# Will this change to a Trainium2 kernel pass its check?

The kernel runs 3 model parts in a row (qformer, siglip, santa) on the 8 cores of one Trainium2 chip. It is written with Tile and Bass and kept as a source tree under src/, which a build step joins into one file. The check builds it, runs it in the instruction-level simulator with the race detector on, and compares the outputs with a reference. The source before the change passes.

## The change

~~~diff
--- a/src/common/norm.py
+++ b/src/common/norm.py
@@ -36,14 +36,10 @@
         return s.op("act", after, kit.act.activation, out, in_, ACT.Identity, bias=stats.nm, scale=stats.rs)
     call = s.engines[engine].tensor_scalar
     return s.op(engine, after, call, out, in_, stats.mv[:, 0:1], stats.rs, ALU.subtract, ALU.mult)
-def turn_wide(s, stats, root, wide, parts, bank, out):
-    rows, n = wide.shape
-    tiles, at, done = n // 128, 0, []
-    for part in parts:
-        width = part.shape[1]
-        done.append(normalize(s, "dve", stats, wide[:, at : at + width], part, [root]))
-        at += width
+def turn_once(s, stats, root, normed, part, bank, out):
+    rows, n = part.shape
+    tiles, done = n // 128, normalize(s, "dve", stats, normed, part, [root])
     turned = s.kit.bf16(bank)[:, : tiles * rows]
-    flipped = flips(s, [(turned[:, t * rows : (t + 1) * rows], wide[:, t::tiles]) for t in range(tiles)], done)
-    return copy(s, "dve", out[:, :], turned, [flipped])
+    moves = [(turned[:, t * rows : (t + 1) * rows], normed[:, t * 128 : (t + 1) * 128]) for t in range(tiles)]
+    return copy(s, "dve", out[:, :], turned, [flips(s, moves, [done])])
 
--- a/src/qformer/fold.py
+++ b/src/qformer/fold.py
@@ -1,5 +1,5 @@
 from src.common import rows as row_chunks
-from src.common.norm import finish_statistics, statistics, turn_wide
+from src.common.norm import finish_statistics, statistics, turn_once
 from src.qformer import config as c
 from src.qformer.close import CHUNKS
 def rows(s, plan, banks):
@@ -22,5 +22,5 @@
         seen = s.op("dve", [rows[i]], kit.dve.bn_stats, stats.st[:, 6 + 6 * i : 12 + 6 * i], plan.y0[:, at])
     again = s.op("dve", [seen], kit.dve.tensor_copy, stats.st[:, 0:6], stats.st[:, 6:12])
     root = finish_statistics(s, stats, eps, again)
-    return turn_wide(s, stats, root, plan.wide, (plan.y0[:, :], plan.y0[:, CHUNKS[0]]), bank, plan.xn0T)
+    return turn_once(s, stats, root, plan.wide[:, :], plan.y0[:, :], bank, plan.xn0T)
 
--- a/src/qformer/plan.py
+++ b/src/qformer/plan.py
@@ -57,7 +57,7 @@
                 "cq_b": bf(64, c.HALF),
             },
         ).values()
-        self.rows, self.wide = lay("act", {"rows0": ([32, c.DIM], F32), "wide0": bf(32, c.NEXT)}, at=12288).values()
+        self.rows, self.wide = lay("act", {"rows0": ([32, c.DIM], F32), "wide0": bf(32, c.DIM)}, at=12288).values()
         self.wire(kit)
         self.vectors(kit)
     def wire(self, kit):
@@ -71,8 +71,8 @@
                 "all2": bf(128, 8, c.COLS),
                 "part": bf(128, c.DIM),
                 "parts": bf(128, c.DIM),
-                "xn0T": bf(128, 32 * c.NEXT // 128),
-                "all_xn0T": bf(128, 8, 32 * c.NEXT // 128),
+                "xn0T": bf(128, 32 * c.TILES),
+                "all_xn0T": bf(128, 8, 32 * c.TILES),
                 "y0": bf(32, c.DIM),
                 "all_y0": bf(128, 2, c.DIM),
             },
--- a/src/santa/config.py
+++ b/src/santa/config.py
@@ -1,5 +1,6 @@
 DIM = 2048
 TILES = DIM // 128
+ONCE_TILES = 9
 ROWS = 96
 BLOCK = ROWS // 8
 HEADS = 16
--- a/src/santa/layer.py
+++ b/src/santa/layer.py
@@ -6,22 +6,21 @@
 ROWS = "R p n -> S p R n"
 def prepare(kit, plan):
     with section(kit, "santa_prepare") as s:
-        s.keep([s.op("pool", (), kit.pool.tensor_copy, plan.norm[:, :, :], plan.norm16[:, :, :])], plan.norm, plan.norm16)
         s.keep([project.join(s, plan)], plan.w, plan.w_kv)
         s.keep([s.op("pool", (), kit.pool.memset, plan.q[:, :, :], 0.0)], plan.q)
         distances(s, plan)
-def columns(kit, plan, wires, received):
+def columns(kit, plan, wires, pack, received):
     with section(kit, "santa_project") as s:
         turned = attention.turn_keys(s, plan, (2, 3, 4, 5), (0, 1, 6, 7))
         keys = attention.keep_keys(s, plan, turned, "act")
         pace(s, 6, 3)
         project.start(s, plan)
-        arrived = project.arrive(s, plan, received)
+        arrived = project.arrive(s, plan, pack, received)
         sent = project.project(s, plan, arrived)
         s.keep([sent], plan.sent)
         s.banks(keys, 0, 1, 6, 7)
         s.banks([sent], 2, 3)
-        s.rest(received, plan.hT, plan.w, plan.b, plan.k, plan.kT, plan.norm)
+        s.rest(received, plan.hT, plan.w, plan.b, plan.k, plan.kT, pack.cols)
         s.rest(kit.consts.eye, kit.consts.ones)
     wires.post("qkv", [scatter(plan.received[:, :, :], plan.sent[:, :], "R (S b) n -> S b R n")])
 def attend(kit, plan, wires):
--- a/src/santa/loads.py
+++ b/src/santa/loads.py
@@ -1,4 +1,4 @@
-from src.common.stream import by_rows, column, row
+from src.common.stream import by_rows, row
 from src.santa import config as c
 def source(kit, plan):
     ins = kit.ins
@@ -7,13 +7,12 @@
     pairs, rest = v[:, 0:256, :].rearrange("b (p j) e -> p b j e", j=2), v[:, 256:320, :].rearrange("b s e -> s b e")
     yield "v of santa", plan.v, [(plan.v[:, :, 0:2, :], pairs), (plan.v[0:64, :, 2, :], rest)]
     yield by_rows("w_o of santa", plan.w_o, ins["santa_w_o"])
-    blocks = lambda name: ins["santa_" + name].rearrange("(p k) n -> p k n", p=128)
-    yield "w_kv of santa", plan.w_kv, [(plan.w_kv[:, i, :, :], blocks(name)) for i, name in enumerate(("w_k", "w_v"))]
-    yield "w_q of santa", plan.w, [(plan.w[:, :, 0 : c.COLS], blocks("w_q"))]
-def late_vectors(kit, plan):
-    ins = kit.ins
-    for i, name in enumerate(("g_a", "b_a")):
-        yield column(plan.norm16, plan.norm16[:, i, :], ins["santa_" + name])
+    tiles = lambda name: ins["santa_" + name].rearrange("(k p) n -> p k n", p=128)
+    yield "w_kv of santa", plan.w_kv, [(plan.w_kv[:, i, :, :], tiles(name)) for i, name in enumerate(("w_k", "w_v"))]
+    yield "w_q of santa", plan.w, [(plan.w[:, :, 0 : c.COLS], tiles("w_q"))]
+def late_vectors(kit, pack):
+    for name in ("g_a", "b_a"):
+        yield from pack.load_flat(name + " of santa", kit.ins["santa_" + name])
 def rows(kit, plan):
     yield row(plan.b_o, kit.ins["santa_b_o"])
     for name, at in (("b_q", 0), ("b_k", c.COLS), ("b_v", c.COLS + c.THIN)):
--- a/src/santa/plan.py
+++ b/src/santa/plan.py
@@ -27,9 +27,8 @@
         }.items():
             setattr(self, name.removeprefix("t_"), tensor)
         rows = {"t_b": bf(1, c.COLS + 2 * c.THIN), "t_b_o": bf(1, c.COLS)}
-        rows |= {"t_norm16": bf(128, 2, c.TILES), "t_norm": ([128, 2, c.TILES], F32)}
         rows |= {"own": bf(2, 32), "own32": ([2, 32], F32)}
-        self.b, self.b_o, self.norm16, self.norm, self.own, self.own32 = lay("vec", rows, vec_at).values()
+        self.b, self.b_o, self.own, self.own32 = lay("vec", rows, vec_at).values()
         self.soft = Soft(kit, "sa", "vec", vec_at + 2048, 128, 2)
     def posts(self, before):
         return {
--- a/src/santa/project.py
+++ b/src/santa/project.py
@@ -6,14 +6,14 @@
 def join(s, plan):
     out = plan.w[:, :, c.COLS :].rearrange("p k (i n) -> p i k n", i=2)
     return s.op("pool", (), s.kit.pool.tensor_copy, out, plan.w_kv[:, :, :, :])
-def arrive(s, plan, received):
-    grouped = received[:, 0:6, :].rearrange("p R (k r) -> p k R r", k=c.TILES)
+def arrive(s, plan, pack, received):
+    grouped = received[:, 0:6, :].rearrange("p R (k r) -> p k R r", k=c.ONCE_TILES)
     marks = []
     for t in range(c.TILES):
+        out = plan.hT[:, t, :].rearrange("p (R r) -> p R r", r=16)
+        cols = pack.col("g_a of santa", t), pack.col("b_a of santa", t)
         engine = ("dve", "act")[t % 2 and t != 13]
-        out = plan.hT[:, t, :].rearrange("p (R r) -> p R r", r=16)
-        cols = plan.norm[:, 0, t : t + 1], plan.norm[:, 1, t : t + 1]
-        marks.append(affine_col(s, engine, out, grouped[:, t, :, :], *cols))
+        marks.append(affine_col(s, engine, out, grouped[:, t % c.ONCE_TILES, :, :], *cols))
     return marks
 def project(s, plan, arrived):
     out = s.kit.f32(2)[: c.ROWS, : c.COLS + 2 * c.THIN]
--- a/src/schedule.py
+++ b/src/schedule.py
@@ -32,7 +32,7 @@
         two = SiglipPlan(kit, one.end)
         three = SantaPlan(kit, two.end)
         loads = [*qformer_source(kit, one), *siglip_source(kit, two), *santa_source(kit, three)]
-        vectors = [*qformer_vectors(kit, one, two.pack), *siglip_vectors(kit, two), *santa_vectors(kit, three)]
+        vectors = [*qformer_vectors(kit, one, two.pack), *siglip_vectors(kit, two), *santa_vectors(kit, two.pack)]
         stream = Stream(kit, between(loads, vectors, "w_up"))
         wires = Exchange(kit, one.posts())
         start(kit, one, two, three)
@@ -44,7 +44,6 @@
         qformer.cross_attention(kit, one, wires, stream)
         plain([*siglip_rows(kit, two), *santa_rows(kit, three)], kit)
         qformer.feed_forward(kit, one, wires, stream, two.pack)
-        siglip.prepare(kit, two)
         qformer.hand_over(kit, one, wires, stream, thin_rows(kit, two))
         wires.close()
         wires = Exchange(kit, two.posts(one))
@@ -56,7 +55,7 @@
         santa.prepare(kit, three)
         wires.close()
         wires = Exchange(kit, three.posts(two))
-        santa.columns(kit, three, wires, two.all_xn3T)
+        santa.columns(kit, three, wires, two.pack, two.all_xn3T)
         siglip.rows_out(kit, two, wires)
         santa.attend(kit, three, wires)
         siglip.output(kit, two, wires)
--- a/src/siglip/attention.py
+++ b/src/siglip/attention.py
@@ -4,12 +4,12 @@
 DIMS = slice(0, c.HEAD)
 UNITS = [(h, i) for h in range(c.HEADS) for i in range(2)]
 def arrive(s, plan, received):
-    grouped = received[:, :, :].rearrange("p R (k t r) -> p k t R r", k=c.TILES, t=2)
+    grouped = received[:, :, :].rearrange("p R (k t r) -> p k t R r", k=c.ONCE_TILES, t=2)
     marks = []
     for t in range(c.TILES):
         out = plan.hT[:, t, :].rearrange("p (t R r) -> p t R r", t=2, r=16)
-        cols = plan.norm_a[:, 0, t : t + 1], plan.norm_a[:, 1, t : t + 1]
-        marks.append(affine_col(s, ("dve", "act")[t % 2], out, grouped[:, t, :, :, :], *cols))
+        cols = plan.pack.col("g_a", t), plan.pack.col("b_a", t)
+        marks.append(affine_col(s, ("dve", "act")[t % 2], out, grouped[:, t % c.ONCE_TILES, :, :, :], *cols))
     return marks
 def project(s, plan, arrived):
     kit, pack = s.kit, plan.pack
--- a/src/siglip/config.py
+++ b/src/siglip/config.py
@@ -11,8 +11,10 @@
 HIDDEN_TILES = 9
 SCALE = 0.11785113
 EPS = 1e-6
+ONCE_TILES = ONCE // 128
 PACKED = {
-    **dict.fromkeys(("g_m", "b_m", "b_up of siglip"), 9),
+    **dict.fromkeys(("g_a", "b_a", "g_m", "b_m", "b_up of siglip"), 9),
+    **dict.fromkeys(("g_a of santa", "b_a of santa"), 16),
     "b_q": 2,
     "b_k": 2,
     "b_v": 2,
--- a/src/siglip/fold.py
+++ b/src/siglip/fold.py
@@ -1,6 +1,6 @@
 from src.common import rows as row_chunks
 from src.common.matmul import copy
-from src.common.norm import finish_statistics, turn_wide
+from src.common.norm import finish_statistics, turn_once
 from src.siglip import config as c
 TWICE = 896
 def rows(s, plan, banks):
@@ -17,5 +17,5 @@
         seen = s.op("dve", rows[: i + 2], kit.dve.bn_stats, entry, chunk)
     again = s.op("dve", [seen], kit.dve.tensor_copy, st[:, 0:12], st[:, 12:24])
     root = finish_statistics(s, stats, eps, again)
-    return turn_wide(s, stats, root, plan.wide, (plan.y1[0:16, :], plan.y1[0:16, :TWICE]), bank, plan.xn3T)
+    return turn_once(s, stats, root, plan.wide[:, :], plan.y1[0:16, :], bank, plan.xn3T)
 
--- a/src/siglip/layer.py
+++ b/src/siglip/layer.py
@@ -5,10 +5,6 @@
 from src.santa import config as after
 from src.siglip import attention, close, fold, mlp
 from src.siglip import config as c
-def prepare(kit, plan):
-    with section(kit, "siglip_scalars") as s:
-        s.op("pool", (), kit.pool.tensor_copy, plan.norm_a[:, :, :], plan.norm_a16[:, :, :])
-        s.rest(plan.norm_a, plan.norm_a16)
 def attend(kit, plan, wires, stream, received):
     with section(kit, "siglip_attention") as s:
         pace(s, 9, 0)
@@ -25,7 +21,7 @@
         s.banks([exps[3]], 7, 0)
         s.keep(arrived[-2:], received)
         s.rest(plan.hT, plan.w_q, plan.w_k, plan.w_v, plan.q, plan.k, plan.v, plan.p, plan.pT)
-        s.rest(plan.norm_a, plan.pack.cols, *plan.soft.tensors)
+        s.rest(plan.pack.cols, *plan.soft.tensors)
         s.rest(kit.consts.eye)
     stream.batch("w_up of siglip", gate)
     thin = scatter(plan.all_b[:, :], plan.mix_b[:, :, :], "R i S n -> S (R i) n")
--- a/src/siglip/loads.py
+++ b/src/siglip/loads.py
@@ -1,9 +1,9 @@
-from src.common.stream import by_blocks, by_rows, column, row
+from src.common.stream import by_rows, row
 from src.siglip import config as c
 def source(kit, plan):
     ins = kit.ins
     for name in ("w_q", "w_k", "w_v"):
-        yield by_blocks(f"{name} of siglip", getattr(plan, name), ins["siglip_" + name])
+        yield by_rows(f"{name} of siglip", getattr(plan, name), ins["siglip_" + name])
     yield "w_o a of siglip", plan.w_o, mix_rows(plan.w_o, ins["siglip_w_o"], 0, 6)
     yield "w_o b of siglip", plan.w_o, mix_rows(plan.w_o, ins["siglip_w_o"], 6, 8)
     yield by_rows("w_up of siglip", plan.w_up, ins["siglip_w_up"])
@@ -21,9 +21,7 @@
     ins, pack = kit.ins, plan.pack
     for name in ("b_q", "b_k"):
         yield pack.load(name, ins["siglip_" + name].rearrange("(h d) -> h d", h=c.HEADS))
-    for i, name in enumerate(("g_a", "b_a")):
-        yield column(plan.norm_a16, plan.norm_a16[:, i, :], ins["siglip_" + name])
-    for name in ("b_v", "g_m", "b_m"):
+    for name in ("b_v", "g_a", "b_a", "g_m", "b_m"):
         yield from pack.load_flat(name, ins["siglip_" + name])
     yield from pack.load_flat("b_up of siglip", ins["siglip_b_up"])
 def rows(kit, plan):
--- a/src/siglip/plan.py
+++ b/src/siglip/plan.py
@@ -24,10 +24,10 @@
                 },
             ),
             **lay("kv", {"s_xn": bf(128, c.DIM), "hmT": bf(128, c.TILES, c.HALF), "s_hid": bf(128, c.HIDDEN_TILES, c.HALF)}),
-            **lay("row", {"x": bf(128, c.ONCE), "x1": bf(128, c.DIM), "wide": bf(16, 2048)}),
+            **lay("row", {"x": bf(128, c.ONCE), "x1": bf(128, c.DIM), "wide": bf(16, c.DIM)}),
             **lay("wire", {"s_mix_a": bf(128, 8, c.HALF), "s_mix_b": bf(c.THIN, 8, c.HALF), "s_all_a": bf(128, 8, c.HALF),
                            "s_all_b": bf(128, c.HALF), "s_part": bf(128, c.DIM), "s_parts": bf(128, c.DIM)}, at=22080),
-            **lay("wire", {"xn3T": bf(128, 256), "all_xn3T": bf(128, 8, 256), "x2_cols": bf(128, 256),
+            **lay("wire", {"xn3T": bf(128, 16 * c.TILES), "all_xn3T": bf(128, 8, 16 * c.TILES), "x2_cols": bf(128, 256),
                            "y1_wide": bf(16, 2048), "y1": bf(32, c.DIM)}),
         }.items():
             setattr(self, name.removeprefix("s_"), tensor)
@@ -35,9 +35,8 @@
         self.pack = Pack(kit, "pack", vec_at, c.PACKED)
         at = vec_at + Pack.size(sum(c.PACKED.values()))
         vectors = {"s_b_o": bf(1, c.DIM), "s_b_down": bf(1, c.DIM)}
-        vectors |= {"s_norm_a16": bf(128, 2, c.TILES), "s_norm_a": ([128, 2, c.TILES], F32)}
-        self.b_o, self.b_down, self.norm_a16, self.norm_a = lay("vec", vectors, at).values()
-        at += 2 * 2 * c.DIM + 64 + 96
+        self.b_o, self.b_down = lay("vec", vectors, at).values()
+        at += 2 * 2 * c.DIM
         self.soft = Soft(kit, "ss", "vec", at, 128, 4)
         self.stats = Stats(kit, "sn", "vec", at + Soft.size(4), 128, 6)
         self.end = at + Soft.size(4) + Stats.size(6)
~~~

## Review

The diff moves g_a and b_a of siglip and santa out of norm_a and norm into two.pack, and deletes siglip.prepare from schedule.py. Following the name Pack from the siglip/plan.py hunk: where is Pack defined, who loads into it, and who rests pack.cols?

~~~text
$ grep -rnE '[Pp]ack\b|PACKED|load_flat' src
src/schedule.py:35:        vectors = [*qformer_vectors(kit, one, two.pack), *siglip_vectors(kit, two), *santa_vectors(kit, three)]
src/schedule.py:46:        qformer.feed_forward(kit, one, wires, stream, two.pack)
src/schedule.py:82:        two.pack.clear(s)
src/common/vectors.py:3:class Pack:
src/common/vectors.py:19:    def load_flat(self, vector, src):
src/qformer/layer.py:133:def feed_forward(kit, plan, wires, stream, pack):
src/qformer/layer.py:139:        columns = scalars.second_close(s, plan, 5), pack.turn(s, 2, "dve")
src/qformer/layer.py:150:        hid = [mlp.up(s, plan, pack, 0, banks[0], normed), mlp.up(s, plan, pack, 1, banks[1])]
src/qformer/layer.py:153:            hid.append(mlp.up(s, plan, pack, m, banks[m]))
src/qformer/layer.py:163:        s.rest(pack.cols, plan.cols_c, *plan.stats.tensors, consts.eye, consts.power, consts.eye4, consts.ones, consts.ones4)
src/qformer/mlp.py:10:def up(s, plan, pack, m, bank, each=None):
src/qformer/mlp.py:13:    return s.op("act", [done], s.kit.act.activation, plan.hid[:, m, :], out, ACT.Gelu_apprx_tanh, bias=pack.col("b_up", m))
src/qformer/loads.py:20:def late_vectors(kit, plan, pack):
src/qformer/loads.py:22:    yield from pack.load_flat("b_up", ins["qformer_b_up"])
src/siglip/config.py:14:PACKED = {
src/siglip/layer.py:28:        s.rest(plan.norm_a, plan.pack.cols, *plan.soft.tensors)
src/siglip/layer.py:60:        s.rest(all_y0, plan.x, plan.b_o, plan.b_down, plan.pack.cols, *plan.stats.tensors)
src/siglip/mlp.py:13:    bias = plan.pack.col("b_up of siglip", m, slice(0, n))
src/siglip/close.py:39:            cols = plan.pack.col("g_m", 3 * i + t), plan.pack.col("b_m", 3 * i + t)
src/siglip/plan.py:4:from src.common.vectors import Pack
src/siglip/plan.py:35:        self.pack = Pack(kit, "pack", vec_at, c.PACKED)
src/siglip/plan.py:36:        at = vec_at + Pack.size(sum(c.PACKED.values()))
src/siglip/attention.py:15:    kit, pack = s.kit, plan.pack
src/siglip/attention.py:23:        q_out = add_col(s, "dve", plan.q[:, h, :], at, pack.col("b_q", h, DIMS), [q_done], c.SCALE)
src/siglip/attention.py:27:        k_out.append(add_col(s, engine, plan.k[:, h, :], k[h], pack.col("b_k", h, DIMS), [done]))
src/siglip/attention.py:63:    kit, pack, rows = s.kit, plan.pack, slice(0, c.THIN)
src/siglip/attention.py:65:    a = add_col(s, "dve", pair(plan.mix_a, 128), kit.f32(4)[:, 0:256], pack.col("b_v", 0), [mixed])
src/siglip/attention.py:66:    b = add_col(s, "act", pair(plan.mix_b, c.THIN), kit.f32(3)[rows, 0:256], pack.col("b_v", 1, rows), [mixed])
src/siglip/loads.py:21:    ins, pack = kit.ins, plan.pack
src/siglip/loads.py:23:        yield pack.load(name, ins["siglip_" + name].rearrange("(h d) -> h d", h=c.HEADS))
src/siglip/loads.py:27:        yield from pack.load_flat(name, ins["siglip_" + name])
src/siglip/loads.py:28:    yield from pack.load_flat("b_up of siglip", ins["siglip_b_up"])
~~~

The grep placed the class at src/common/vectors.py line 3, clear at schedule.py line 82, and the turn on bank 2 with dve at qformer/layer.py line 139. Reading the class: how are rows of the pack counted, how large is the tile, and does 128 rows limit the transpose now that four more entries are packed?

~~~text
$ cat -n src/common/vectors.py | sed -n '1,60p'
1	from src.common.arena import F32
2	from src.common.matmul import copy, flips
3	class Pack:
4	    def __init__(self, kit, name, at, rows):
5	        self.kit, self.row, n = kit, {}, 0
6	        for vector, count in rows.items():
7	            self.row[vector] = n
8	            n += count
9	        self.n = n
10	        self.rows = kit.place(f"{name}_rows", "vec", at, [n, 128])
11	        self.cols = kit.place(f"{name}_cols", "vec", at + 256, [128, n], F32)
12	    @staticmethod
13	    def size(rows):
14	        return 256 + (4 * rows + 31) // 32 * 32
15	    def load(self, vector, src, row=0, at=0):
16	        r = self.row[vector] + row
17	        rows, width = src.shape
18	        return self.rows, self.rows[r : r + rows, at : at + width], src
19	    def load_flat(self, vector, src):
20	        full = src.shape[0] // 128
21	        yield self.load(vector, src[: full * 128].rearrange("(a b) -> a b", b=128))
22	        if src.shape[0] % 128:
23	            yield self.load(vector, src[full * 128 :].unsqueeze(0), row=full)
24	    def clear(self, s):
25	        s.keep([s.op("pool", (), self.kit.pool.memset, self.rows[:, :], 0.0)], self.rows)
26	    def turn(self, s, bank, engine):
27	        turned = self.kit.bf16(bank)[:, : self.n]
28	        flipped = flips(s, [(turned, self.rows[:, :])])
29	        done = copy(s, engine, self.cols[:, :], turned, [flipped])
30	        s.keep([flipped], self.rows)
31	        s.keep([done], self.cols)
32	        return done
33	    def col(self, vector, k=0, parts=slice(0, 128)):
34	        c = self.row[vector] + k
35	        return self.cols[parts, c : c + 1]
~~~

load_flat gives one row per 128 entries and writes a remainder as a short last row, load takes the rows of its source as they are, clear zeroes rows, and turn transposes all rows once on the given bank. Reading schedule.py, which the diff changes: in what order do loads, clear, vectors, turn, siglip attend and santa columns stand, and can santa's vectors arrive after the turn?

~~~text
$ cat -n src/schedule.py | sed -n '1,80p'
1	from concourse import mybir
2	from concourse.bass import ds
3	from src.common.arena import Arena
4	from src.common.consts import Consts
5	from src.common.exchange import Exchange
6	from src.common.kit import Kit
7	from src.common.matmul import preload
8	from src.common.order import section
9	from src.common.stream import Stream, small
10	from src.qformer import layer as qformer
11	from src.qformer.loads import early_vectors
12	from src.qformer.loads import late_vectors as qformer_vectors
13	from src.qformer.loads import source as qformer_source
14	from src.qformer.plan import Plan as QformerPlan
15	from src.santa import layer as santa
16	from src.santa.loads import late_vectors as santa_vectors
17	from src.santa.loads import rows as santa_rows
18	from src.santa.loads import source as santa_source
19	from src.santa.plan import Plan as SantaPlan
20	from src.santa.plan import constants as santa_constants
21	from src.siglip import layer as siglip
22	from src.siglip.loads import late_vectors as siglip_vectors
23	from src.siglip.loads import rows as siglip_rows
24	from src.siglip.loads import source as siglip_source
25	from src.siglip.loads import thin_rows
26	from src.siglip.plan import Plan as SiglipPlan
27	def run(tc, ins, outs):
28	    with tc.nc.sbuf_tensor("slab", [128, Arena.total()], mybir.dt.uint8), tc.manual_schedule():
29	        kit = Kit(tc, ins, outs, tc.nc.sbuf_base - Arena.total())
30	        kit.consts = Consts(kit)
31	        one = QformerPlan(kit)
32	        two = SiglipPlan(kit, one.end)
33	        three = SantaPlan(kit, two.end)
34	        loads = [*qformer_source(kit, one), *siglip_source(kit, two), *santa_source(kit, three)]
35	        vectors = [*qformer_vectors(kit, one, two.pack), *siglip_vectors(kit, two), *santa_vectors(kit, three)]
36	        stream = Stream(kit, between(loads, vectors, "w_up"))
37	        wires = Exchange(kit, one.posts())
38	        start(kit, one, two, three)
39	        stream.batch("w_ck", flight=5)
40	        qformer.self_attention(kit, one, wires)
41	        qformer.source_rows(kit, one, stream)
42	        qformer.first_close(kit, one, wires, stream)
43	        qformer.cross_start(kit, one, wires, stream)
44	        qformer.cross_attention(kit, one, wires, stream)
45	        plain([*siglip_rows(kit, two), *santa_rows(kit, three)], kit)
46	        qformer.feed_forward(kit, one, wires, stream, two.pack)
47	        siglip.prepare(kit, two)
48	        qformer.hand_over(kit, one, wires, stream, thin_rows(kit, two))
49	        wires.close()
50	        wires = Exchange(kit, two.posts(one))
51	        qformer.rows_out(kit, one, wires)
52	        siglip.attend(kit, two, wires, stream, one.all_xn0T)
53	        qformer.output(kit, one, wires)
54	        siglip.feed_forward(kit, two, wires, stream, one.all_y0)
55	        siglip.hand_over(kit, two, wires, stream, three)
56	        santa.prepare(kit, three)
57	        wires.close()
58	        wires = Exchange(kit, three.posts(two))
59	        santa.columns(kit, three, wires, two.all_xn3T)
60	        siglip.rows_out(kit, two, wires)
61	        santa.attend(kit, three, wires)
62	        siglip.output(kit, two, wires)
63	        santa.finish(kit, three, wires, two.x2_cols)
64	        wires.close()
65	        santa.output(kit, three)
66	def between(loads, vectors, name):
67	    at = [load[0] for load in loads].index(name) + 1
68	    return [*loads[:at], ("vec2", None, vectors), *loads[at:]]
69	def plain(loads, kit):
70	    assert len(loads) == 6
71	    for _, dst, src in loads:
72	        kit.sp.dma_start(dst, src)
73	def start(kit, one, two, three):
74	    with section(kit, "start") as s:
75	        zeros = kit.consts.fill(s)
76	        kit.read_half("dve")
77	        read = s.op("dve", (), kit.dve.memset, three.own32[:, ds(kit.half["dve"], 1)], 0.0)
78	        for line, loads in zip(("vec0", "vec1"), early_vectors(kit, one)):
79	            small(s, line, "act", loads)
80	        built = kit.consts.build(s)
~~~

The late vectors of line 35 form one load named vec2 placed right after w_up, the early ones go out in start under vec0 and vec1, and start holds pack.clear at line 82. Following Stream and small from schedule.py into src/common/stream.py: how is vec2 issued and awaited, and how do by_rows and by_blocks lay the weights out?

~~~text
$ cat -n src/common/stream.py | sed -n '1,80p'
1	from src.common.order import RING, section
2	class Stream:
3	    def __init__(self, kit, loads):
4	        self.kit, self.todo, self.turn = kit, list(loads), 0
5	    def batch(self, until, gate=None, flight=RING):
6	        kit, started = self.kit, []
7	        with section(kit, "stream") as s:
8	            if gate is not None:
9	                kit.sp.wait_ge(kit.lines.gate, gate)
10	            name, vectors = None, {}
11	            while name != until:
12	                name, tensor, parts = self.todo.pop(0)
13	                if name.startswith("vec"):
14	                    vectors.setdefault(name, []).extend(t for t, _, _ in parts)
15	                    for _, dst, src in parts:
16	                        s.mark(name, kit.sp.dma_start(dst, src), 16)
17	                    continue
18	                marks = []
19	                for dst, src in parts:
20	                    line = f"load{self.turn % RING}"
21	                    self.turn += 1
22	                    if len(started) >= flight:
23	                        s.wait("sp", started[-flight])
24	                    started.append(s.mark(line, kit.sp.dma_start(dst, src), 16))
25	                    marks.append(started[-1])
26	                s.keep(marks, tensor)
27	            for line, tensors in vectors.items():
28	                s.keep([(line, s.count[line])], *unique(tensors))
29	def unique(tensors):
30	    return {id(tensor): tensor for tensor in tensors}.values()
31	def small(s, line, queue, loads):
32	    for _, dst, src in loads:
33	        mark = s.mark(line, s.engines[queue].dma_start(dst, src), 16)
34	    s.keep([mark], *unique(tensor for tensor, _, _ in loads))
35	def by_rows(name, tensor, src):
36	    return name, tensor, [(tensor[:, :, :], src.rearrange("(k p) n -> p k n", p=128))]
37	def by_blocks(name, tensor, src):
38	    return name, tensor, [(tensor[:, :, :], src.rearrange("(p k) n -> p k n", p=128))]
39	def column(tensor, dst, src):
40	    return tensor, dst, src.rearrange("(p k) -> p k", p=128)
41	def row(tensor, src, at=0):
42	    rows, n = tensor.shape[0], src.shape[0]
43	    src = src.unsqueeze(0)
44	    return tensor, tensor[:, at : at + n], src if rows == 1 else src.to_broadcast([rows, n])
~~~

stream.py showed vec2 as one semaphore line with 16 per DMA, its rows kept under the final count, and by_rows as tile-major, by_blocks as partition-major. The diff resizes placements in wire, row, act and vec. Which constants and region sizes do the configs and src/common/arena.py give?

~~~text
$ grep -rnE '^(DIM|NEXT|ONCE|TILES|HALF|COLS|THIN|CHUNKS|TWICE|RING|HIDDEN[A-Z_]*) ?=|^    "b_[a-z]+|"b_up": |"(wire|vec|act|row)"|vec_at|\.end\b' src
src/schedule.py:32:        two = SiglipPlan(kit, one.end)
src/schedule.py:33:        three = SantaPlan(kit, two.end)
src/schedule.py:79:            small(s, line, "act", loads)
src/common/norm.py:35:    if engine == "act":
src/common/norm.py:36:        return s.op("act", after, kit.act.activation, out, in_, ACT.Identity, bias=stats.nm, scale=stats.rs)
src/common/arena.py:5:    "vec": 26624,
src/common/arena.py:6:    "act": 21760,
src/common/arena.py:13:    "row": 11264,
src/common/arena.py:14:    "wire": 33792,
src/common/stream.py:13:                if name.startswith("vec"):
src/common/order.py:2:ENGINES = ("pe", "act", "dve", "pool")
src/common/order.py:3:RING = 8
src/common/order.py:16:        self.engines = {"pe": kit.pe, "act": kit.act, "dve": kit.dve, "pool": kit.pool, "sp": kit.sp}
src/common/vectors.py:10:        self.rows = kit.place(f"{name}_rows", "vec", at, [n, 128])
src/common/vectors.py:11:        self.cols = kit.place(f"{name}_cols", "vec", at + 256, [128, n], F32)
src/common/matmul.py:26:    if engine == "act":
src/common/matmul.py:27:        return s.op("act", after, s.kit.act.activation, out, in_, ACT.Identity, bias=col)
src/common/matmul.py:34:    mark = s.op("act", after, s.kit.act.activation, consts.spill[:, :], consts.zeros[:, 0:1], func)
src/common/matmul.py:64:    if engine == "act":
src/common/matmul.py:65:        return s.op("act", after, s.kit.act.activation, out, in_, ACT.Identity, bias=bias, scale=gain)
src/common/matmul.py:68:    if scale is not None and engine != "act":
src/common/matmul.py:70:    if engine == "act":
src/common/matmul.py:71:        return s.op("act", after, s.kit.act.activation, out, in_, ACT.Copy, scale=1.0 if scale is None else scale)
src/common/softmax.py:19:    return s.op("act", after, call, p, scores, ACT.Exp, bias=soft.nb[rows, cols], scale=scale, accum_out=soft.sm[rows, cols])
src/qformer/selfattn.py:31:    k_a_out = add_col(s, "act", plan.k_a[:, :], k_a, plan.cols_self[:, 2:3], [k_a_done])
src/qformer/selfattn.py:32:    k_b_out = add_col(s, "act", plan.k_b[:, :], k_b, plan.cols_self[LOW, 3:4], [k_b_done])
src/qformer/selfattn.py:54:    v_out = copy(s, "act", plan.v[:, 1, :], v_1[0], [v_1[1]])
src/qformer/selfattn.py:58:    banks, engines, turned = (4, 0, 5), ("dve", "dve", "act"), []
src/qformer/selfattn.py:84:        add_col(s, "act", out[:, 128:192], second, bias[:, 1:2], [marks[2]]),
src/qformer/cross.py:38:        marks.append(s.op("act", top, kit.act.activation, p, half, kit.ACT.Exp, **how))
src/qformer/config.py:1:DIM = 768
src/qformer/config.py:2:TILES = DIM // 128
src/qformer/config.py:3:NEXT = DIM + 384
src/qformer/config.py:4:HALF = 128
src/qformer/config.py:8:COLS = HEAD * HEADS
src/qformer/config.py:13:HIDDEN = 768
src/qformer/layer.py:15:        for engine in ("act", "dve"):
src/qformer/layer.py:37:        tiles = (0, 2, "act"), (1, 3, "dve"), (2, 4, "act"), (3, 0, "dve")
src/qformer/layer.py:53:        paired, keys = source.pair_weights(s, plan, 0, plan.w_ck, "act"), []
src/qformer/layer.py:82:        evacs = [source.values(s, plan, 0, 0, "act"), source.values(s, plan, 2, 1, "dve")]
(114 lines in all)
~~~

That grep gave qformer DIM 768 and NEXT 1152, vec 26624 bytes, wire 33792, row 11264, but its 40 lines did not reach siglip's config. Following section, s.rest and s.keep used around the hunks, src/common/order.py decides waits: what does keep replace, what does rest free, and may pack.cols be read by santa.columns after siglip rests it?

~~~text
$ cat -n src/common/order.py | sed -n '1,80p'
1	from contextlib import contextmanager
2	ENGINES = ("pe", "act", "dve", "pool")
3	RING = 8
4	VECTORS = 3
5	class Lines:
6	    def __init__(self, tc):
7	        names = [*ENGINES, *(f"load{k}" for k in range(RING)), *(f"vec{k}" for k in range(VECTORS))]
8	        self.semaphores = {name: tc.alloc_semaphore(name) for name in names}
9	        self.gate, self.opened = tc.alloc_semaphore("gate"), 0
10	def whole(tensor):
11	    return tensor[tuple(slice(None) for _ in tensor.shape)]
12	class Section:
13	    def __init__(self, kit, lines, done):
14	        self.kit, self.lines, self.done = kit, lines, done
15	        self.count, self.reached, self.first, self.fixed = {}, {}, None, {}
16	        self.engines = {"pe": kit.pe, "act": kit.act, "dve": kit.dve, "pool": kit.pool, "sp": kit.sp}
17	    def mark(self, line, ins, by=1):
18	        ins.then_inc(self.lines[line], by)
19	        self.count[line] = self.count.get(line, 0) + by
20	        self.first = self.first or (line, self.count[line])
21	        return line, self.count[line]
22	    def wait(self, engine, *marks):
23	        for mark in marks:
24	            line, n = mark
25	            if self.reached.get((engine, line), 0) < n:
26	                self.engines[engine].wait_ge(self.lines[line], n)
27	                self.reached[engine, line] = n
28	    def op(self, engine, after, call, *args, **kwargs):
29	        self.wait(engine, *after)
30	        return self.mark(engine, call(*args, **kwargs))
31	    def gate(self, *marks):
32	        self.wait("pool", *marks)
33	        lines = self.kit.lines
34	        self.kit.pool.nop().then_inc(lines.gate, 1)
35	        lines.opened += 1
36	        return lines.opened
37	    def keep(self, marks, *tensors):
38	        for t in tensors:
39	            if id(t) in self.kit.fixed:
40	                self.fixed[id(t)] = t
41	        for line, n in marks:
42	            more = [whole(t) for t in tensors if id(t) not in self.fixed]
43	            self.done.setdefault((self.lines[line], n), []).extend(more)
44	    def rest(self, *tensors):
45	        self.keep([*self.count.items()], *tensors)
46	    def banks(self, marks, *numbers):
47	        self.keep(marks, *(self.kit.arena.banks[k] for k in numbers))
48	@contextmanager
49	def section(kit, name):
50	    done = {}
51	    with kit.tc.tile_critical(name=name, done=done):
52	        s = Section(kit, kit.lines.semaphores, done)
53	        yield s
54	        s.rest()
55	        if s.fixed:
56	            line, n = s.first
57	            done.setdefault((s.lines[line], n), []).extend(whole(t) for t in s.fixed.values())
~~~

order.py showed that keep lists tensors under a semaphore count for tile_critical, and that rest uses the counts reached when it is called, so repeated rests look permissible. From qformer's feed_forward, which the diff leaves alone and which calls pack.turn on bank 2 at line 139: which waits and which readers surround the turn, when is vec2 issued, and what uses bank 2 next?

~~~text
$ cat -n src/qformer/layer.py | sed -n '105,184p'
105	        exps = [cross.exponentials(s, plan, 1, SCORES, ())]
106	        first = cross.turn(s, plan, 0, 2, cross.spread(s, plan, 0, ()))
107	        warm(s, 2, 4)
108	        tops = cross.peaks(s, plan, 2, SCORES, scored)
109	        turned = [first("act")]
110	        exps.append(cross.exponentials(s, plan, 2, SCORES, [tops]))
111	        second = cross.turn(s, plan, 1, 3, cross.spread(s, plan, 1, exps[0]))
112	        turned.append(second("dve"))
113	        warm(s, 3, 4)
114	        marks = [cross.mix(s, plan, CROSS_MIX, h, turned[h]) for h in range(2)]
115	        third = cross.turn(s, plan, 2, 4, cross.spread(s, plan, 2, exps[1]))
116	        warm(s, 1, 7)
117	        turned.append(third("dve"))
118	        marks.append(cross.mix(s, plan, CROSS_MIX, 2, turned[2]))
119	        mixed = selfattn.finish_mix(s, CROSS_MIX, marks, plan.cols_a[:, 16:18], plan.mix2)
120	        s.keep(mixed, plan.mix2)
121	        s.banks([mixed[0]], 5)
122	        s.banks([mixed[1]], 6)
123	        s.banks([exps[1][1], marks[2]], 0, 1, 7)
124	        s.banks([turned[0]], 2)
125	        s.banks([turned[1]], 3)
126	        s.banks([turned[2]], 4)
127	        s.keep([scored[1]], plan.cq_b, plan.ck_b)
128	        s.keep([marks[2]], plan.cv, plan.cpT)
129	        s.rest(plan.cp, plan.cols_a)
130	        s.rest(*plan.soft.tensors, kit.consts.eye)
131	    stream.batch("w_down", gate)
132	    wires.post("mix2", [gather(plan.all2[:, :, :], plan.mix2[:, :], ROWS)])
133	def feed_forward(kit, plan, wires, stream, pack):
134	    consts, rows, sums, banks = kit.consts, (0, 1), (4, 7), (5, 6, 0, 1, 2, 3)
135	    stream.batch("w_v of siglip", kit.lines.opened + 1)
136	    with section(kit, "feed_forward") as s:
137	        preload(s, kit.ACT.Gelu_apprx_tanh)
138	        close.residual_turned(s, rows, plan.b_co, plan.x1T)
139	        columns = scalars.second_close(s, plan, 5), pack.turn(s, 2, "dve")
140	        mlp.start(s, plan, sums)
141	        touch(s, 3, plan.w_co[:, 5, 0:384])
142	        picked = close.pick(s, plan, plan.all2)
143	        s.keep(picked, plan.all2)
144	        s.gate(picked[0])
145	        projected = close.project(s, plan, rows, plan.mixT, plan.w_co, picked)
146	        gate = s.gate(projected[1])
147	        s.keep(projected, plan.w_co)
148	        s.wait("pe", *columns)
149	        normed = close.norm(s, plan, rows, (2, 3), projected, plan.x2T, plan.cols_c, lambda: pace(s, 7, 5))
150	        hid = [mlp.up(s, plan, pack, 0, banks[0], normed), mlp.up(s, plan, pack, 1, banks[1])]
151	        mlp.residual(s, plan, sums)
152	        for m in range(2, 6):
153	            hid.append(mlp.up(s, plan, pack, m, banks[m]))
154	            mlp.down(s, plan, m - 2, sums, hid[m - 2])
155	        mlp.down(s, plan, 4, sums, hid[4])
156	        summed = mlp.down(s, plan, 5, sums, hid[5])
157	        out = mlp.finish(s, plan, sums, summed)
158	        s.keep(out, plan.part)
159	        s.banks([out[0]], 4)
160	        s.banks([out[1]], 7)
161	        s.banks([hid[5]], 5, 6, 0, 1, 3)
162	        s.rest(plan.x1T, plan.x2T, plan.mixT, plan.xn, plan.w_up, plan.w_down, plan.hid, plan.b_co, plan.b_down)
163	        s.rest(pack.cols, plan.cols_c, *plan.stats.tensors, consts.eye, consts.power, consts.eye4, consts.ones, consts.ones4)
164	        s.banks([hid[5]], 2)
165	        pace(s, 8, 5)
166	    stream.batch("w_o a of siglip", gate)
167	    wires.post("parts", [scatter(plan.parts[:, :], plan.part[:, :], "R (S r) n -> S (R r) n")])
168	def hand_over(kit, plan, wires, stream, thin):
169	    consts = kit.consts
170	    with section(kit, "fold") as s:
171	        preload(s, kit.ACT.Exp)
172	        small(s, "vec1", "act", thin)
173	        summed, rows = fold.rows(s, plan, (5, 6))
174	        gate = s.gate(summed[0])
175	        s.keep(summed[1:], plan.parts)
176	        pace(s, 13, 1)
177	        done = fold.hand_over(s, plan, 0, after.EPS, rows)
178	        s.keep(rows, plan.y0)
179	        s.keep([done], plan.xn0T)
180	        s.banks([done], 0, 5, 6)
181	        s.rest(plan.rows, plan.wide, plan.y0, plan.g_m, plan.b_m, *plan.stats.tensors[:4])
182	        s.rest(consts.fold, consts.eye, consts.power)
183	    stream.batch("w_o b of siglip", gate)
184	    wires.post("xn0", [gather(plan.all_xn0T[:, :, :], plan.xn0T[:, :], ROWS)])
~~~

The turn stands in feed_forward, after the w_down batch at line 131, and bank 2 is kept only to hid[5]; vec2 precedes it in the queue, as line 68 places it after w_up. Hazards named: pack rows above 128 or vec overflow, wire tiles moved onto live ones, posts with old widths. Where does siglip/plan.py place and post its tiles?

~~~text
$ cat -n src/siglip/plan.py | sed -n '1,75p'
1	from src.common.arena import BF16, F32
2	from src.common.norm import Stats
3	from src.common.softmax import Soft
4	from src.common.vectors import Pack
5	from src.siglip import config as c
6	class Plan:
7	    def __init__(self, kit, vec_at):
8	        bf = lambda *shape: (list(shape), BF16)
9	        lay = kit.line_up
10	        for name, tensor in {
11	            **lay("a4", {f"w_{n}": bf(128, c.TILES, c.COLS) for n in "qkv"}),
12	            **lay("a2", {"s_w_o": bf(128, c.TILES, c.DIM)}),
13	            **lay("a1", {"s_w_up": bf(128, c.TILES, c.HIDDEN)}),
14	            **lay("a0", {"s_w_down": bf(128, c.HIDDEN_TILES, c.DIM)}),
15	            **lay(
16	                "act",
17	                {
18	                    "hT": bf(128, c.TILES, c.POSITIONS),
19	                    "s_q": bf(c.HEAD, c.HEADS, c.POSITIONS),
20	                    "s_k": bf(c.HEAD, c.HEADS, c.POSITIONS),
21	                    "s_v": bf(128, 2, 3 * c.HEAD),
22	                    "s_p": bf(128, 4, c.POSITIONS),
23	                    "s_pT": bf(128, c.HEADS, 2, c.POSITIONS),
24	                },
25	            ),
26	            **lay("kv", {"s_xn": bf(128, c.DIM), "hmT": bf(128, c.TILES, c.HALF), "s_hid": bf(128, c.HIDDEN_TILES, c.HALF)}),
27	            **lay("row", {"x": bf(128, c.ONCE), "x1": bf(128, c.DIM), "wide": bf(16, 2048)}),
28	            **lay("wire", {"s_mix_a": bf(128, 8, c.HALF), "s_mix_b": bf(c.THIN, 8, c.HALF), "s_all_a": bf(128, 8, c.HALF),
29	                           "s_all_b": bf(128, c.HALF), "s_part": bf(128, c.DIM), "s_parts": bf(128, c.DIM)}, at=22080),
30	            **lay("wire", {"xn3T": bf(128, 256), "all_xn3T": bf(128, 8, 256), "x2_cols": bf(128, 256),
31	                           "y1_wide": bf(16, 2048), "y1": bf(32, c.DIM)}),
32	        }.items():
33	            setattr(self, name.removeprefix("s_"), tensor)
34	        self.all_y1 = kit.nc.dram_tensor("all_y1", [2, 8, 16, c.DIM], BF16)
35	        self.pack = Pack(kit, "pack", vec_at, c.PACKED)
36	        at = vec_at + Pack.size(sum(c.PACKED.values()))
37	        vectors = {"s_b_o": bf(1, c.DIM), "s_b_down": bf(1, c.DIM)}
38	        vectors |= {"s_norm_a16": bf(128, 2, c.TILES), "s_norm_a": ([128, 2, c.TILES], F32)}
39	        self.b_o, self.b_down, self.norm_a16, self.norm_a = lay("vec", vectors, at).values()
40	        at += 2 * 2 * c.DIM + 64 + 96
41	        self.soft = Soft(kit, "ss", "vec", at, 128, 4)
42	        self.stats = Stats(kit, "sn", "vec", at + Soft.size(4), 128, 6)
43	        self.end = at + Soft.size(4) + Stats.size(6)
44	    def posts(self, before):
45	        return {
46	            "y0": [before.all_y0[:, :, :]],
47	            "mix3": [self.all_a[:, :, :], self.all_b[:, :]],
48	            "parts3": [self.parts[:, :]],
49	            "xn3": [self.all_xn3T[:, :, :]],
50	            "cols3": [self.x2_cols[:, :]],
51	        }
~~~

siglip/plan.py showed posts that take whole tiles, so widths follow the tiles; the first wire group starts at 22080 and the second at 0, shrinking from xn3T onward. Santa shares wire and vec: do santa/plan.py lines give tiles that now meet live siglip ones, and where does the softmax lie after two.end?

~~~text
$ cat -n src/santa/plan.py | sed -n '1,60p'
1	from src.common.arena import BF16, F32
2	from src.common.softmax import Soft
3	from src.santa import config as c
4	class Plan:
5	    def __init__(self, kit, vec_at):
6	        bf = lambda *shape: (list(shape), BF16)
7	        lay = kit.line_up
8	        for name, tensor in {
9	            **lay("a4", {"t_w": bf(128, c.TILES, c.COLS + 2 * c.THIN)}),
10	            **lay("a2", {"w_kv": bf(128, 2, c.TILES, c.THIN)}),
11	            **lay("a3", {"t_k": bf(128, 6, 5, 128), "t_v": bf(128, c.BLOCK, 3, 128)}),
12	            **lay("act", {"t_kT": bf(128, c.BLOCK, c.KEYS), "t_w_o": bf(128, c.TILES, c.COLS)}),
13	            **lay("kv", {"t_hT": bf(128, c.TILES, c.ROWS), "t_q": bf(128, c.BLOCK, 32), "k_row": bf(c.BLOCK, 128)}),
14	            **lay("row", {"t_p": bf(128, 2, c.KEYS), "t_pT": bf(128, 3, c.BLOCK * c.HEADS), "far": bf(2, 6, c.KEYS)}),
15	            **lay(
16	                "wire",
17	                {
18	                    "t_sent": bf(c.ROWS, c.COLS + 2 * c.THIN),
19	                    "received": bf(c.BLOCK, 8, c.COLS + 2 * c.THIN),
20	                    "t_mix": bf(128, c.HEADS * c.BLOCK),
21	                    "t_all_mix": bf(128, 8, c.HEADS * c.BLOCK),
22	                    "t_y2": bf(c.ROWS, c.COLS),
23	                },
24	                at=22080,
25	            ),
26	            **lay("out", {"t_all_y2": bf(c.ROWS, 8, c.COLS)}),
27	        }.items():
28	            setattr(self, name.removeprefix("t_"), tensor)
29	        rows = {"t_b": bf(1, c.COLS + 2 * c.THIN), "t_b_o": bf(1, c.COLS)}
30	        rows |= {"t_norm16": bf(128, 2, c.TILES), "t_norm": ([128, 2, c.TILES], F32)}
31	        rows |= {"own": bf(2, 32), "own32": ([2, 32], F32)}
32	        self.b, self.b_o, self.norm16, self.norm, self.own, self.own32 = lay("vec", rows, vec_at).values()
33	        self.soft = Soft(kit, "sa", "vec", vec_at + 2048, 128, 2)
34	    def posts(self, before):
35	        return {
36	            "y1": [before.all_y1[:, :, :, :]],
37	            "qkv": [self.received[:, :, :]],
38	            "mix": [self.all_mix[:, :, :]],
39	            "y2": [self.all_y2[:, :, :]],
40	        }
41	def constants(s, plan):
42	    pool = s.kit.pool
43	    own = plan.own32[:, :].rearrange("p (j g) -> p j g", j=2)
44	    blank = s.op("pool", (), pool.memset, own, 0.0)
45	    select = {"out": own, "in_": own, "compare_op": s.kit.ALU.not_equal, "fill": 1.0, "base": 0}
46	    made = s.op("pool", [blank], pool.affine_select, **select, pattern=[[-1, 2], [0, 16]], channel_multiplier=1)
47	    done = s.op("pool", [made], pool.tensor_copy, plan.own[:, :], plan.own32[:, :])
48	    s.keep([done], plan.own, plan.own32)
49	def distances(s, plan):
50	    pool, new = s.kit.pool, plan.far[:, :, c.PAST :]
51	    s.op("pool", (), pool.memset, plan.far[:, :, : c.PAST], 0.0)
52	    blank = s.op("pool", (), pool.memset, new, c.FAR)
53	    select = {"out": new, "in_": new, "compare_op": s.kit.ALU.not_equal, "fill": 0.0, "base": 0}
54	    select |= {"pattern": [[2, 6], [-1, c.BLOCK]], "channel_multiplier": 1}
55	    s.keep([s.op("pool", [blank], pool.affine_select, **select)], plan.far)
~~~

santa/plan.py gave row, act and wire tiles beside those that shrink or move, its wire group starting at 22080, and softmax at vec_at + 2048. From the siglip/config.py hunk: what are all PACKED entries and constants there, and what does the siglip fold use besides wide?

~~~text
$ grep -rnE '^[A-Z_]+ = |^    ("b_|\*\*)|y1_wide|plan\.wide|norm_a|x2_cols' src/siglip
src/siglip/config.py:1:DIM = 1152
src/siglip/config.py:2:TILES = DIM // 128
src/siglip/config.py:3:ONCE = 768
src/siglip/config.py:4:HALF = 128
src/siglip/config.py:5:POSITIONS = 256
src/siglip/config.py:6:HEAD = 72
src/siglip/config.py:7:HEADS = 2
src/siglip/config.py:8:COLS = HEAD * HEADS
src/siglip/config.py:9:THIN = COLS - 128
src/siglip/config.py:10:HIDDEN = 1076
src/siglip/config.py:11:HIDDEN_TILES = 9
src/siglip/config.py:12:SCALE = 0.11785113
src/siglip/config.py:13:EPS = 1e-6
src/siglip/config.py:14:PACKED = {
src/siglip/config.py:15:    **dict.fromkeys(("g_m", "b_m", "b_up of siglip"), 9),
src/siglip/config.py:16:    "b_q": 2,
src/siglip/config.py:17:    "b_k": 2,
src/siglip/config.py:18:    "b_v": 2,
src/siglip/config.py:19:    "b_up": 6,
src/siglip/layer.py:10:        s.op("pool", (), kit.pool.tensor_copy, plan.norm_a[:, :, :], plan.norm_a16[:, :, :])
src/siglip/layer.py:11:        s.rest(plan.norm_a, plan.norm_a16)
src/siglip/layer.py:28:        s.rest(plan.norm_a, plan.pack.cols, *plan.soft.tensors)
src/siglip/layer.py:79:        s.rest(plan.y1, plan.wide, next_plan.k, next_plan.kT, *plan.stats.tensors[:4])
src/siglip/layer.py:84:        s.keep([fold.widen(s, plan)], plan.y1_wide, plan.y1)
src/siglip/layer.py:85:    wires.post("cols3", [scatter(plan.x2_cols[:, :], plan.y1_wide[:, :], "R r (S n) -> S (R r) n")])
src/siglip/close.py:6:CHUNKS = rows.cuts(3)
src/siglip/plan.py:30:            **lay("wire", {"xn3T": bf(128, 256), "all_xn3T": bf(128, 8, 256), "x2_cols": bf(128, 256),
src/siglip/plan.py:31:                           "y1_wide": bf(16, 2048), "y1": bf(32, c.DIM)}),
src/siglip/plan.py:38:        vectors |= {"s_norm_a16": bf(128, 2, c.TILES), "s_norm_a": ([128, 2, c.TILES], F32)}
src/siglip/plan.py:39:        self.b_o, self.b_down, self.norm_a16, self.norm_a = lay("vec", vectors, at).values()
src/siglip/plan.py:50:            "cols3": [self.x2_cols[:, :]],
src/siglip/fold.py:5:TWICE = 896
src/siglip/fold.py:10:    copy(s, "pool", plan.y1_wide[:, : c.DIM], plan.y1[0:16, :])
src/siglip/fold.py:11:    return copy(s, "pool", plan.y1_wide[:, c.DIM :], plan.y1[0:16, :TWICE])
src/siglip/fold.py:20:    return turn_wide(s, stats, root, plan.wide, (plan.y1[0:16, :], plan.y1[0:16, :TWICE]), bank, plan.xn3T)
src/siglip/attention.py:4:DIMS = slice(0, c.HEAD)
src/siglip/attention.py:5:UNITS = [(h, i) for h in range(c.HEADS) for i in range(2)]
src/siglip/attention.py:11:        cols = plan.norm_a[:, 0, t : t + 1], plan.norm_a[:, 1, t : t + 1]
src/siglip/loads.py:25:        yield column(plan.norm_a16, plan.norm_a16[:, i, :], ins["siglip_" + name])
~~~

The config gives 27 + 2 + 2 + 2 + 6 = 39 rows before and 39 + 2*9 + 2*16 = 89 after, below 128; cols grow from 160 to 384 bytes and 160 bytes of norm_a16 and norm_a leave. The fold uses y1_wide separately from wide. From the qformer/plan.py hunk: where does one.end stand, and where do xn0T, y0 and all_y0 move within wire?

~~~text
$ cat -n src/qformer/plan.py | sed -n '40,119p'
40	                "w_co": bf(128, c.TILES, c.DIM),
41	            },
42	        ).values()
43	        self.w_up, self.w_down = lay("a3", {"w_up": bf(128, c.TILES, c.HIDDEN), "w_down": bf(128, c.TILES, c.DIM)}).values()
44	        self.ck_a, self.ck_b, self.cv = lay(
45	            "kv", {"ck_a": bf(128, 2, c.OWN), "ck_b": bf(64, 2, c.OWN), "cv": bf(128, 8, c.COLS)}
46	        ).values()
47	        self.w_cq, self.mixT, self.xn, self.x1T, self.x2T, self.hid, self.cq_a, self.cq_b = lay(
48	            "row",
49	            {
50	                "w_cq": bf(128, c.TILES, c.COLS),
51	                "mixT": bf(128, c.TILES, c.HALF),
52	                "xn": bf(128, c.DIM),
53	                "x1T": bf(128, c.TILES, c.HALF),
54	                "x2T": bf(128, c.TILES, c.HALF),
55	                "hid": bf(128, c.TILES, c.HALF),
56	                "cq_a": bf(128, c.HALF),
57	                "cq_b": bf(64, c.HALF),
58	            },
59	        ).values()
60	        self.rows, self.wide = lay("act", {"rows0": ([32, c.DIM], F32), "wide0": bf(32, c.NEXT)}, at=12288).values()
61	        self.wire(kit)
62	        self.vectors(kit)
63	    def wire(self, kit):
64	        bf = lambda *shape: (list(shape), BF16)
65	        placed = kit.line_up(
66	            "wire",
67	            {
68	                "mix1": bf(128, c.COLS),
69	                "all1": bf(128, 8, c.COLS),
70	                "mix2": bf(128, c.COLS),
71	                "all2": bf(128, 8, c.COLS),
72	                "part": bf(128, c.DIM),
73	                "parts": bf(128, c.DIM),
74	                "xn0T": bf(128, 32 * c.NEXT // 128),
75	                "all_xn0T": bf(128, 8, 32 * c.NEXT // 128),
76	                "y0": bf(32, c.DIM),
77	                "all_y0": bf(128, 2, c.DIM),
78	            },
79	        )
80	        for name, tensor in placed.items():
81	            setattr(self, name, tensor)
82	    def posts(self):
83	        return {
84	            "keys a": [self.ck_a[:, 1, :]],
85	            "keys b": [self.ck_b[:, 1, :]],
86	            "values": [self.cv[:, 4:8, :]],
87	            "mix1": [self.all1[:, :, :]],
88	            "mix2": [self.all2[:, :, :]],
89	            "parts": [self.parts[:, :]],
90	            "xn0": [self.all_xn0T[:, :, :]],
91	        }
92	    def vectors(self, kit):
93	        row = lambda n: ([1, n], BF16)
94	        items = {name: row(c.COLS) for name in ("b_q", "b_k", "b_v", "b_cq", "b_ck", "b_cv")}
95	        items |= {name: row(c.DIM) for name in ("b_o", "b_co", "b_down", "g_a", "b_a", "g_c", "b_c")}
96	        items |= {f"cols_{name}": ([128, n], F32) for name, n in (("self", 6), ("a", 18), ("c", 12))}
97	        items |= dict.fromkeys(("g_m", "b_m"), ([32, c.DIM], BF16))
98	        at = 0
99	        for name, tensor in kit.line_up("vec", items, at).items():
100	            setattr(self, name, tensor)
101	        at = 6 * 384 + 7 * 2 * c.DIM + 3 * 32 + 2 * 64 + 2 * 2 * c.DIM
102	        self.soft = Soft(kit, "qs", "vec", at, 128, 12)
103	        self.stats = Stats(kit, "qn", "vec", at + Soft.size(12), 128, 3)
104	        self.end = at + Soft.size(12) + Stats.size(3)
~~~

qformer/plan.py gave xn0T at 9984 and all_y0 ending at 18048 after the change, below 22080; the vec formula before softmax and statistics gives 16352, so the exact vec end is still open. From the diff's removed names: is any caller of turn_wide, column, norm16 or prepare left, and what sizes do Soft and Stats return?

~~~text
$ grep -rnE 'turn_wide|norm16|norm_a\b|plan\.norm\b|\.prepare\(|column\(|by_blocks|def (size|flips|line_up|place)|return .*// 32|return [0-9]+ (\+|\*)|return .*\* (rows|n|heads|chunks|groups)$|transpose|assert' src
src/schedule.py:47:        siglip.prepare(kit, two)
src/schedule.py:56:        santa.prepare(kit, three)
src/schedule.py:70:    assert len(loads) == 6
src/common/norm.py:12:    def size(chunks):
src/common/norm.py:13:        return (24 * chunks + 31) // 32 * 32 + 128
src/common/norm.py:39:def turn_wide(s, stats, root, wide, parts, bank, out):
src/common/arena.py:29:    def place(self, name, zone, at, shape, dtype=BF16):
src/common/arena.py:34:        assert at % 32 == 0 and at + need <= size, (name, zone, at, need, size)
src/common/arena.py:36:    def line_up(self, zone, items, at=0):
src/common/stream.py:37:def by_blocks(name, tensor, src):
src/common/stream.py:39:def column(tensor, dst, src):
src/common/vectors.py:13:    def size(rows):
src/common/vectors.py:14:        return 256 + (4 * rows + 31) // 32 * 32
src/common/matmul.py:12:def flips(s, moves, after=(), base=0):
src/common/matmul.py:16:        ins = s.kit.pe.transpose(out, in_, s.kit.consts.eye[rows, rows])
src/common/softmax.py:12:    def size(n):
src/common/softmax.py:13:        return (4 * n + 31) // 32 * 32 * 3
src/qformer/fold.py:2:from src.common.norm import finish_statistics, statistics, turn_wide
src/qformer/fold.py:25:    return turn_wide(s, stats, root, plan.wide, (plan.y0[:, :], plan.y0[:, CHUNKS[0]]), bank, plan.xn0T)
src/qformer/loads.py:1:from src.common.stream import by_blocks, by_rows, row
src/qformer/loads.py:11:    yield from (load(by_blocks, name) for name in ("w_k", "w_q", "w_v"))
src/qformer/loads.py:13:    yield load(by_blocks, "mem")
src/qformer/loads.py:14:    yield load(by_blocks, "w_ck")
src/qformer/loads.py:15:    yield load(by_blocks, "w_cv")
src/qformer/loads.py:16:    yield load(by_blocks, "w_cq")
src/qformer/loads.py:18:    yield load(by_blocks, "w_up")
src/santa/layer.py:9:        s.keep([s.op("pool", (), kit.pool.tensor_copy, plan.norm[:, :, :], plan.norm16[:, :, :])], plan.norm, plan.norm16)
src/santa/layer.py:24:        s.rest(received, plan.hT, plan.w, plan.b, plan.k, plan.kT, plan.norm)
src/santa/project.py:15:        cols = plan.norm[:, 0, t : t + 1], plan.norm[:, 1, t : t + 1]
src/santa/plan.py:30:        rows |= {"t_norm16": bf(128, 2, c.TILES), "t_norm": ([128, 2, c.TILES], F32)}
src/santa/plan.py:32:        self.b, self.b_o, self.norm16, self.norm, self.own, self.own32 = lay("vec", rows, vec_at).values()
src/santa/loads.py:16:        yield column(plan.norm16, plan.norm16[:, i, :], ins["santa_" + name])
src/build.py:87:            assert isinstance(n.ctx, ast.Load) and n.lineno == n.end_lineno, f"{at}: not supported"
src/build.py:181:    def place(name):
src/siglip/layer.py:10:        s.op("pool", (), kit.pool.tensor_copy, plan.norm_a[:, :, :], plan.norm_a16[:, :, :])
src/siglip/layer.py:11:        s.rest(plan.norm_a, plan.norm_a16)
src/siglip/layer.py:28:        s.rest(plan.norm_a, plan.pack.cols, *plan.soft.tensors)
src/siglip/plan.py:38:        vectors |= {"s_norm_a16": bf(128, 2, c.TILES), "s_norm_a": ([128, 2, c.TILES], F32)}
src/siglip/plan.py:39:        self.b_o, self.b_down, self.norm_a16, self.norm_a = lay("vec", vectors, at).values()
src/siglip/fold.py:3:from src.common.norm import finish_statistics, turn_wide
(45 lines in all)
~~~

The last grep showed that the callers of turn_wide and the uses of norm16 and norm_a on its 40 printed lines of 45 are lines that the diff replaces. Soft.size and Stats.size close the sum, and arena.py line 34 checks it. Matmul.py line 16 slices eye by rows. Placements of consts and the exchange code were not read. Does the changed kernel pass?

## Verdict

1. The change sends each normalized row once, orders siglip and santa features tile-major, and moves g_a and b_a into two.pack.
2. Values: 768 = 6*128 and 1152 = 9*128, so feature t*128+p repeats as tile t%6 or t%9, partition p. The changed weight loads use (k p), as load_flat rows do. This agrees.
3. Pack: 39+18+32 = 89 rows, below 128; schedule.py line 82 clears them. Stream lines 13-16 and 28 put the DMAs of vec2 under one final count. Line 68 of schedule.py queues vec2 after w_up, and the w_down batch (qformer/layer.py line 131) precedes pack.turn at line 139.
4. The casts into norm_a and norm disappear. pack.cols is kept at the turn's copy, and the later readers, santa.columns included, rest it. order.py line 45 permits repeated rests.
5. Vec: one.end = 16352+192+224 = 16768; two.end = 16768+640+4608+96+288 = 22400; santa's softmax ends at 22400+2048+96 = 24544, below 26624.
6. Wire: all_y0 ends at 18048, below 22080. Siglip's second group ends at 9504, over mix1 to parts, which are earlier stages. The posts into wire take whole tiles.
7. Weighing most: remote writes into moved wire tiles. Exchange was not read, so this stays open, but the new overlaps are with tiles of earlier stages. The likely outcome is a pass.

Forecast: passes.

## The check

~~~text
tile_stack_qformer_siglip_santa.py: 40 modules, 1855 lines
Relative error of output 0 in the simulator: 4.841e-03
Relative error of output 1 in the simulator: 5.892e-03
Relative error of output 2 in the simulator: 6.662e-03
1 passed
~~~

## What the pass rests on

The check passed, with relative errors between 4.841e-03 and 6.662e-03. The order that vectors.py lines 26-32 demand is that vec2 has filled the pack's rows before its one turn; santa's gains newly depend on it. In src/, which names are loaded before and after the turn, and which batch calls bound them?

~~~text
$ grep -rnE 'stream\.batch\(|yield (by_rows\(|"|load\()|pack\.(turn|load_flat)|santa_vectors|between\(|def (late_vectors|source|between)' src
src/schedule.py:16:from src.santa.loads import late_vectors as santa_vectors
src/schedule.py:35:        vectors = [*qformer_vectors(kit, one, two.pack), *siglip_vectors(kit, two), *santa_vectors(kit, two.pack)]
src/schedule.py:36:        stream = Stream(kit, between(loads, vectors, "w_up"))
src/schedule.py:39:        stream.batch("w_ck", flight=5)
src/schedule.py:65:def between(loads, vectors, name):
src/qformer/layer.py:33:def source_rows(kit, plan, stream):
src/qformer/layer.py:46:    stream.batch("w_cq", gate)
src/qformer/layer.py:70:    stream.batch("w_co", gate)
src/qformer/layer.py:99:    stream.batch("vec2", gate)
src/qformer/layer.py:131:    stream.batch("w_down", gate)
src/qformer/layer.py:135:    stream.batch("w_v of siglip", kit.lines.opened + 1)
src/qformer/layer.py:139:        columns = scalars.second_close(s, plan, 5), pack.turn(s, 2, "dve")
src/qformer/layer.py:166:    stream.batch("w_o a of siglip", gate)
src/qformer/layer.py:183:    stream.batch("w_o b of siglip", gate)
src/qformer/loads.py:7:def source(kit, plan):
src/qformer/loads.py:10:    yield "x", plan.xs, [(plan.xs[:, :, :], ins["qformer_x"].rearrange("(i p) n -> p i n", p=128))]
src/qformer/loads.py:12:    yield "w_o", plan.w_o, mix_rows(plan.w_o, ins["qformer_w_o"])
src/qformer/loads.py:13:    yield load(by_blocks, "mem")
src/qformer/loads.py:14:    yield load(by_blocks, "w_ck")
src/qformer/loads.py:15:    yield load(by_blocks, "w_cv")
src/qformer/loads.py:16:    yield load(by_blocks, "w_cq")
src/qformer/loads.py:17:    yield "w_co", plan.w_co, mix_rows(plan.w_co, ins["qformer_w_co"])
src/qformer/loads.py:18:    yield load(by_blocks, "w_up")
src/qformer/loads.py:19:    yield load(by_rows, "w_down")
src/qformer/loads.py:20:def late_vectors(kit, plan, pack):
src/qformer/loads.py:22:    yield from pack.load_flat("b_up", ins["qformer_b_up"])
src/santa/loads.py:3:def source(kit, plan):
src/santa/loads.py:6:    yield "k of santa", plan.k, [(plan.k[:, :, :, :], k.rearrange("(m i) (p j) e -> (i p) m j e", i=2, j=5))]
src/santa/loads.py:8:    yield "v of santa", plan.v, [(plan.v[:, :, 0:2, :], pairs), (plan.v[0:64, :, 2, :], rest)]
src/santa/loads.py:9:    yield by_rows("w_o of santa", plan.w_o, ins["santa_w_o"])
src/santa/loads.py:11:    yield "w_kv of santa", plan.w_kv, [(plan.w_kv[:, i, :, :], tiles(name)) for i, name in enumerate(("w_k", "w_v"))]
src/santa/loads.py:12:    yield "w_q of santa", plan.w, [(plan.w[:, :, 0 : c.COLS], tiles("w_q"))]
src/santa/loads.py:13:def late_vectors(kit, pack):
src/santa/loads.py:15:        yield from pack.load_flat(name + " of santa", kit.ins["santa_" + name])
src/siglip/layer.py:26:    stream.batch("w_up of siglip", gate)
src/siglip/layer.py:31:    stream.batch("w_o of santa", kit.lines.opened + 1)
src/siglip/layer.py:77:    stream.batch("w_q of santa", gate)
src/siglip/loads.py:3:def source(kit, plan):
src/siglip/loads.py:6:        yield by_rows(f"{name} of siglip", getattr(plan, name), ins["siglip_" + name])
src/siglip/loads.py:7:    yield "w_o a of siglip", plan.w_o, mix_rows(plan.w_o, ins["siglip_w_o"], 0, 6)
(46 lines in all)
~~~

The grep showed batch vec2 at qformer/layer.py line 99, so vec2 goes out there, earlier than the w_down batch named before; batch line 166 begins after w_v of siglip. A later santa load would likely leave the cleared zeros as gains and biases. In src/santa/layer.py, how does the output come from hT through attend and finish?

~~~text
$ cat -n src/santa/layer.py | sed -n '1,79p'
1	from src.common.exchange import gather, scatter
2	from src.common.matmul import pace, touch, warm
3	from src.common.order import section
4	from src.santa import attention, close, project
5	from src.santa.plan import distances
6	ROWS = "R p n -> S p R n"
7	def prepare(kit, plan):
8	    with section(kit, "santa_prepare") as s:
9	        s.keep([project.join(s, plan)], plan.w, plan.w_kv)
10	        s.keep([s.op("pool", (), kit.pool.memset, plan.q[:, :, :], 0.0)], plan.q)
11	        distances(s, plan)
12	def columns(kit, plan, wires, pack, received):
13	    with section(kit, "santa_project") as s:
14	        turned = attention.turn_keys(s, plan, (2, 3, 4, 5), (0, 1, 6, 7))
15	        keys = attention.keep_keys(s, plan, turned, "act")
16	        pace(s, 6, 3)
17	        project.start(s, plan)
18	        arrived = project.arrive(s, plan, pack, received)
19	        sent = project.project(s, plan, arrived)
20	        s.keep([sent], plan.sent)
21	        s.banks(keys, 0, 1, 6, 7)
22	        s.banks([sent], 2, 3)
23	        s.rest(received, plan.hT, plan.w, plan.b, plan.k, plan.kT, pack.cols)
24	        s.rest(kit.consts.eye, kit.consts.ones)
25	    wires.post("qkv", [scatter(plan.received[:, :, :], plan.sent[:, :], "R (S b) n -> S b R n")])
26	def attend(kit, plan, wires):
27	    with section(kit, "santa_attention") as s:
28	        attention.start_scores(s, plan)
29	        pace(s, 4, 0)
30	        *ready, values = attention.spread(s, plan)
31	        warm(s, 2, 0)
32	        scored = attention.scores(s, plan, ready)
33	        exps, last, mixed = attention.attend(s, plan, scored, values)
34	        s.keep([mixed], plan.mix)
35	        s.banks([mixed], 0, 3, 4)
36	        s.banks([exps[1]], 5, 6)
37	        s.banks([last], 7)
38	        s.rest(plan.received, plan.q, plan.k_row, plan.kT, plan.v, plan.p, plan.pT, plan.own, plan.far)
39	        s.rest(*plan.soft.tensors, kit.consts.eye)
40	    wires.post("mix", [gather(plan.all_mix[:, :, :], plan.mix[:, :], ROWS)])
41	def finish(kit, plan, wires, x):
42	    with section(kit, "santa_close") as s:
43	        warm(s, 2, 2)
44	        close.residual(s, plan, x)
45	        touch(s, 2, plan.w_o[:, 15, :])
46	        pace(s, 6, 2)
47	        done = close.project(s, plan)
48	        s.keep([done], plan.y2)
49	        s.banks([done], 1, 2)
50	        s.rest(x, plan.all_mix, plan.w_o, plan.b_o, kit.consts.eye, kit.consts.ones)
51	    wires.to_first("y2", lambda rank: [(plan.all_y2[:, rank, :], plan.y2[:, :])])
52	def output(kit, plan):
53	    kit.sp.dma_start(kit.outs[2][:, :].rearrange("p (R n) -> p R n", R=8), plan.all_y2[:, :, :])
~~~

The diff shows that project.arrive fills hT, and the last read that its marks go to project.project, whose result is scattered to received, which attend rests before output 2 is written; neither showed how large hT's share of that output is. The patch defers only santa's gain and bias loads past the single turn. Does the order of those loads decide whether output 2 is right?

The changed kernel transposes the whole pack once, in feed_forward at qformer/layer.py line 139. Santa's gains and biases must therefore be in pack.rows before that turn, since pack.cols is not refreshed from later rows. With their DMAs queued after w_v of siglip, they leave in the batch of line 166, after the turn. Tile likely orders the late writes after the turn's read, so no race should follow: the turn should copy the zeros from pack.clear, every hT tile of santa should become zero, and its queries, keys and values should shrink to biases.

~~~diff
--- a/src/schedule.py
+++ b/src/schedule.py
@@ -32,8 +32,9 @@
         two = SiglipPlan(kit, one.end)
         three = SantaPlan(kit, two.end)
         loads = [*qformer_source(kit, one), *siglip_source(kit, two), *santa_source(kit, three)]
-        vectors = [*qformer_vectors(kit, one, two.pack), *siglip_vectors(kit, two), *santa_vectors(kit, two.pack)]
-        stream = Stream(kit, between(loads, vectors, "w_up"))
+        vectors = [*qformer_vectors(kit, one, two.pack), *siglip_vectors(kit, two)]
+        late = [*santa_vectors(kit, two.pack)]
+        stream = Stream(kit, between(between(loads, vectors, "w_up"), late, "w_v of siglip"))
         wires = Exchange(kit, one.posts())
         start(kit, one, two, three)
         stream.batch("w_ck", flight=5)
~~~

Likely wrong values: the build and the race detector should pass, outputs 0 and 1 should keep their errors of 4.841e-03 and 5.892e-03, and output 2 should fail the comparison with a relative error well above 6.662e-03.

~~~text
tile_stack_qformer_siglip_santa.py: 40 modules, 1856 lines
Relative error of output 0 in the simulator: 4.841e-03
Relative error of output 1 in the simulator: 5.892e-03
Relative error of output 2 in the simulator: 2.336e-01
E   AssertionError: relative error 2.336187e-01 > 2e-2 in output 2
E   assert 0.23361873916645481 < 0.02
1 failed
~~~

## Why

In the changed kernel, santa's g_a and b_a reach pack.rows with the other vec2 loads, which batch("vec2") at qformer/layer.py line 99 issues before feed_forward calls pack.turn at line 139. That turn transposes the rows and copies them to pack.cols, from which project.arrive takes santa's gains and biases. The changed kernel passed; with only these santa loads queued after w_v of siglip, outputs 0 and 1 kept their errors, while output 2 reached 2.336e-01 against a limit of 2e-2. That the turn then copied the zeros of pack.clear is likely from the source, but the run does not isolate it. In these runs, the check passed with all pack loads issued before the turn, and output 2 failed with santa's gain and bias loads issued after it.

Read before the verdict: src/common/vectors.py:1-60, src/schedule.py:1-80, src/common/stream.py:1-80, src/common/order.py:1-80, src/qformer/layer.py:105-184, src/siglip/plan.py:1-75, src/santa/plan.py:1-60, src/qformer/plan.py:40-119.
